# Will this change to a Trainium2 kernel pass its check?

The kernel runs 3 model parts in a row (pythia410, gru, glmedge) on the 8 cores of one Trainium2 chip. It is written with Tile and Bass and kept as a source tree under src/, which a build step joins into one file. The check builds it, runs it in the instruction-level simulator with the race detector on, and compares the outputs with a reference. The source before the change passes.

## The change

~~~diff
--- a/src/common/exchange.py
+++ b/src/common/exchange.py
@@ -18,4 +18,8 @@
         for i in range(min(self.k, self.depth)):
             turns = (self.k - i - 1) // self.depth + 1
             lane.wait((self.sent[i], inc * turns), (self.arrive[i], 16 * turns))
+def hello(tc, lanes):
+    heard, told = tc.alloc_semaphore("hello"), tc.alloc_semaphore("hello_told")
+    ins = lanes.pool.eng.remote_sem_update_broadcast(heard, told)
+    return (heard, ins.ins.remote_sem_inc()), (told, ins.ins.local_sem_inc())
 
--- /dev/null
+++ b/src/common/sections.py
@@ -0,0 +1,13 @@
+import re
+def touched(nc, before, tensors):
+    body = [i for b in nc.m.functions[0].blocks for i in b.instructions][before:]
+    names = {n for i in body for n in re.findall(r"@([\w/]+?)_set", str(i))}
+    return [t[:] if len(t.shape) < 2 else t[(slice(None),) * len(t.shape)] for t in tensors if t.name in names]
+def count(nc):
+    return sum(len(b.instructions) for b in nc.m.functions[0].blocks)
+def close(lanes, fin):
+    for lane in (lanes.pe, lanes.act, lanes.dve, lanes.pool, lanes.sp):
+        if lane.n:
+            lane.wait((lane.sem, lane.n))
+        lane.eng.nop().then_inc(fin, 1)
+
--- a/src/gru/loads.py
+++ b/src/gru/loads.py
@@ -1,10 +1,10 @@
 from src.common.names import P, bass
-def vectors(v, stream, i):
+def vectors(v, stream, i, pid):
     for name in ("g_m", "b_m", "b_mup", "b_o", "b_mdown"):
         v.load(stream, "g_" + name, i[name][:])
+    for g in range(3):
+        v.load(stream, f"g_b_in{g}", i["b_in"][bass.ds(pid * P + g * 1024, P)])
 def recurrent(m, stream, i, pid):
-    b = i["b_in"].rearrange("(o c) -> o c", o=1)
-    m.brow_in = [stream.load(m.brow[:, g, :], b[:, bass.ds(pid * P + g * 1024, P)]) for g in range(3)]
     m.h0_in = [stream.load(m.h0[:, 0:8, :], i["h0"].rearrange("b (k p) -> b k p", p=P)),
                stream.load(m.h0[:, 8, :], i["h0"][:, bass.ds(pid * P, P)])]
     for w, k in (("win", "w_in"), ("wbk", "w_back")):
--- a/src/gru/mlp.py
+++ b/src/gru/mlp.py
@@ -71,6 +71,6 @@
     r = act.mark(act.eng.copy(m.rows[0:n, :], out))
     bank.free = (r,)
     dst = y1d[s0 * B:s1 * B, :].rearrange("p (r c) -> p r c", c=P)
-    m.rows_in, m.rows_sent = X.rows1.gather(dst, m.rows[0:n, :], "R p c -> S p R c", r)
+    m.rows_in[s0], m.rows_sent = X.rows1.gather(dst, m.rows[0:n, :], "R p c -> S p R c", r)
     yield 0.07
 
--- a/src/gru/plan.py
+++ b/src/gru/plan.py
@@ -4,7 +4,7 @@
 def table():
     gates = [(k, (P, B), F32) for k in ("rb", "nt", "z", "u", "v", "w", "state")]
     return [("win", (P, KT, 3, P), BF16), ("wbk", (P, KT, 3, P), BF16), ("wo", (P, KT, P), BF16), ("wup", (P, KT, 2 * P), BF16),
-            ("wdn", (P, 2 * KT, P), BF16), ("brow", (1, 3, P), BF16), ("h0", (B, 9, P), BF16), ("hT", (P, STEPS + 1, KT, B), BF16),
+            ("wdn", (P, 2 * KT, P), BF16), ("bcol", (P, 3, B), BF16), ("h0", (B, 9, P), BF16), ("hT", (P, STEPS + 1, KT, B), BF16),
             ("th", (P, 2 * B), F32), ("mine", (P, 2, B), BF16), *gates, ("bup", (P, 2), F32),
             ("x1", (P, STEPS * B), F32), ("x1b", (P, P), BF16), ("xa", (P, KT, P), BF16), ("cc", (P, KT, P), BF16),
             ("sq", (P, KT, P), BF16), ("rs", (P, 3, P), F32), ("hid", (P, 2, P), BF16), ("hg", (P, CORES, 2, P), BF16),
@@ -14,5 +14,6 @@
     m = SimpleNamespace(**t)
     m.bank_free, m.sent, m.state_in, m.th_free, m.h_in = [None] * 2, [None] * 2, None, None, {}
     m.x1b_sent = m.hid_sent = m.rows_sent = m.yg_sent = None
+    m.rows_in = {}
     return m, end
 
--- a/src/gru/prepare.py
+++ b/src/gru/prepare.py
@@ -2,8 +2,12 @@
 from src.common.pe import chain, turn
 from src.common.fold import fold
 from src.gru.config import B, KT
-def state(L, m, k, ring):
+def state(L, m, v, k, ring):
     pe, dve = L.pe, L.dve
+    dve.wait(v.ready)
+    for g in range(3):
+        ins = dve.eng.tensor_copy(m.bcol[:, g, :], v.bf16(f"g_b_in{g}").to_broadcast([P, B]))
+    m.bcol_in = dve.mark(ins)
     bank = ring.take(pe)
     pe.wait(k.ready, *m.h0_in)
     out = bank.bf16(BF16, 9, B)
--- a/src/gru/steps.py
+++ b/src/gru/steps.py
@@ -2,12 +2,12 @@
 from src.gru.config import B, KT
 def drive(L, m, k, xg, xg_in, s):
     pe, bank = L.pe, m.banks[s % 2]
-    pe.wait(xg_in[s // 2], m.bank_free[s % 2], *m.brow_in, *m.win_in, k.ready)
+    pe.wait(xg_in[s // 2], m.bank_free[s % 2], m.bcol_in, *m.win_in, k.ready)
     for g in range(3):
-        out = bank.f32(4, B)[:, g, :]
-        pe.eng.matmul(out, m.brow[0:1, g, :], k.ones[0:1, 0:B], start=(g == 0), stop=False)
+        if g == 0:
+            pe.eng.matmul(bank.f32(3 * B), k.ident[:], m.bcol[:].rearrange("p g b -> p (g b)"), start=True, stop=False)
         for i in range(KT):
-            pe.eng.matmul(out, m.win[:, i, g, :], xg[:, i, s * B:(s + 1) * B], start=False, stop=False)
+            pe.eng.matmul(bank.f32(4, B)[:, g, :], m.win[:, i, g, :], xg[:, i, s * B:(s + 1) * B], start=False, stop=False)
         yield 0.3
 def step(L, m, X, s):
     pe, act, dve = L.pe, L.act, L.dve
--- a/src/main.py
+++ b/src/main.py
@@ -4,9 +4,10 @@
 from src.common import consts
 from src.common.arena import SIZE, Arena
 from src.common.banks import Ring, all_banks
-from src.common.exchange import Channel
+from src.common.exchange import Channel, hello
 from src.common.lanes import Lanes
 from src.common.names import BF16, F32, P
+from src.common.sections import close, count, touched
 from src.common.stream import Stream
 from src.common.vectors import Vectors
 from src.common.vectors import table as vector_table
@@ -35,15 +36,31 @@
         print("arena end", at, "of", SIZE)
         banks = all_banks(nc, stack)
         w.ring, w.g.banks = Ring(banks[0:6]), banks[6:8]
-        with tc.tile_critical(name="all"):
-            w.L = L = Lanes(tc)
-            w.S, w.Q = Stream(tc, L.sp, "w", 16), Stream(tc, L.act, "v", 12)
-            w.X = SimpleNamespace(**{n: Channel(tc, L, n, d) for n, d in CHANNELS.items()})
-            w.v = Vectors(w.k)
-            w.k.ready = consts.make(L, w.k)
-            schedule.everything(w)
-            for ch in vars(w.X).values():
-                ch.settle(L.pool)
-        for o, d in zip(outs, (w.y0d, w.y1d, w.y2d)):
-            nc.sync.dma_start(out=o[:, :], in_=d[:, :])
+        tensors = [r.t for r in banks] + [t for m in (w.k, w.p, w.g, w.e) for t in vars(m).values() if hasattr(t, "manual_sbuf_range")]
+        store(tc, w, outs, schedule.parts(w), tensors + [w.y0d, w.y1d, w.y2d])
+def start(tc, w):
+    w.L = L = Lanes(tc)
+    w.S, w.Q = Stream(tc, L.sp, "w", 16), Stream(tc, L.act, "v", 12)
+    w.X = SimpleNamespace(**{n: Channel(tc, L, n, d) for n, d in CHANNELS.items()})
+    w.v = Vectors(w.k)
+    w.hello = hello(tc, L)
+    w.k.ready = consts.make(L, w.k)
+def store(tc, w, outs, parts, tensors):
+    fin, more = tc.alloc_semaphore("fin"), True
+    while more:
+        done, before = {}, count(tc.nc)
+        with tc.tile_critical(done=done):
+            if not hasattr(w, "L"):
+                start(tc, w)
+            rows, marks = next(parts)
+            more = rows[-1][2] != outs[rows[-1][0]].shape[0] or rows[-1][0] != 2
+            w.L.pool.wait(*marks)
+            if not more:
+                for ch in vars(w.X).values():
+                    ch.settle(w.L.pool)
+                w.L.pool.wait(*w.hello)
+            close(w.L, fin)
+            done[fin, 5] = touched(tc.nc, before, tensors)
+        for n, first, last in rows:
+            tc.nc.sync.dma_start(out=outs[n][first:last, :], in_=(w.y0d, w.y1d, w.y2d)[n][first:last, :])
 
--- a/src/pythia410/ln.py
+++ b/src/pythia410/ln.py
@@ -1,5 +1,4 @@
 from src.common.names import ALU, BF16, P
-from src.common.norms import rsqrt
 from src.common.pe import turn
 from src.pythia410.config import EPS, KT, D
 def norm(L, m, k, ring, X, j):
@@ -12,8 +11,12 @@
     dve.wait(a)
     a = dve.mark(e.bn_aggr(m.mv[0:n, j, :], m.st[0:n, j].rearrange("p a s -> p (a s)")))
     dve.wait(a)
-    _, r = rsqrt(dve, dve, m.rs[0:n, j:j + 1], m.mv[0:n, j, 1:2], EPS, [m.sc[0:n, i, j:j + 1] for i in range(3)])
-    dve.wait(r)
+    a = dve.mark(e.tensor_scalar(m.rs[0:n, j:j + 1], m.mv[0:n, j, 1:2], EPS, None, op0=ALU.add))
+    dve.wait(a)
+    a = dve.mark(e.reciprocal(m.rs[0:n, j:j + 1], m.rs[0:n, j:j + 1]))
+    act.wait(a)
+    a = act.mark(act.eng.sqrt(m.rs[0:n, j:j + 1], m.rs[0:n, j:j + 1]))
+    dve.wait(a)
     a = dve.mark(e.tensor_scalar(m.xh[0:n, j, :], x, m.mv[0:n, j, 0:1], m.rs[0:n, j:j + 1], op0=ALU.subtract, op1=ALU.mult))
     yield 0.0
     bank = ring.take(pe)
@@ -27,6 +30,12 @@
         m.xs_in[c] = act.mark(act.eng.copy(m.xs[:, c], tx[:, :, 32 * i:32 * i + 32]))
     bank.free = (m.xs_in[c],)
     yield 0.3
+def warm(L, k, ring):
+    bank = ring.take(L.pe)
+    L.pe.wait(k.ready)
+    for _ in range(24):
+        ins = L.pe.eng.matmul(bank.f32(4, P), k.ident[:], k.ones[:].unsqueeze(1).to_broadcast([P, 4, P]), start=True, stop=True)
+    bank.free = (L.pe.mark(ins),)
 def send(m, X, c, *after):
     m.land_in[c], _ = X.xhat.gather(m.land[:, c % 3], m.xs[:, c], "R p k t -> S p R k t", m.xs_in[c], *after)
 def spread(L, m, c):
--- a/src/pythia410/plan.py
+++ b/src/pythia410/plan.py
@@ -5,7 +5,7 @@
     return [("land", (P, 3, CORES, KT, 32), BF16, (0, 3)), ("xT1", (P, KT, CH), BF16, (0, 3)), ("xT0", (P, KT, CH), BF16), ("wqkv", (P, KT, 384), BF16), ("wup", (P, KT, 512), BF16), ("xb", (P, 2, 2, CH), BF16), ("sq", (P, 2, 2, CH), BF16), ("tn", (P, 2, 2, CH), BF16)]
 def back():
     return [("bqkv", (P, 6, 64), F32), ("brow", (1, 3, P), BF16), ("bup", (P, 4), F32), ("bout", (P, 1), F32),
-            ("vecb", (P, 38), BF16), ("vec", (P, 38), F32), ("cs", (P, 2, 8, NT), BF16), ("st", (P, 2, 2, 6), F32), ("mv", (P, 2, 2), F32), ("rs", (P, 2), F32), ("sc", (P, 3, 2), F32),
+            ("vecb", (P, 38), BF16), ("vec", (P, 38), F32), ("cs", (P, 2, 8, NT), BF16), ("st", (P, 2, 2, 6), F32), ("mv", (P, 2, 2), F32), ("rs", (P, 2), F32), 
             ("fr", (P, 2, 4, 16), F32), ("m4", (P, 2, 4, 4, 8), F32), ("qb", (P, 2, 4, 64), BF16),
             ("wdn", (P, 4, D), BF16), ("wo", (P, D), BF16), ("qk", (66, 4, T), BF16), ("va", (P, NT, 2, 65), BF16),
             ("mx", (P, 2, 2, 4), F32), ("nm", (P, 2, 2), BF16), ("xs", (P, CHUNKS, KT, 32), BF16), ("pT", (P, 4, NT, P), BF16, (1, 5)), ("rc", (P, 2, 2), F32),
--- a/src/schedule.py
+++ b/src/schedule.py
@@ -11,7 +11,7 @@
 from src.gru.config import GROUPS
 from src.pythia410 import attend, loads, prepare
 from src.pythia410.down import down
-from src.pythia410.ln import norm, send, spread
+from src.pythia410.ln import norm, send, spread, warm
 from src.pythia410.qkv import qkv
 from src.pythia410.total import total
 from src.pythia410.up import up
@@ -23,29 +23,31 @@
     loads.vectors(p, Q, w.pi)
     loads.small(p, Q, w.pi)
     loads.up_weights(p, S, w.pi)
-    loads.down_weights(p, S, w.pi)
-    A, B, C = norm(L, p, k, ring, w.X, 0), norm(L, p, k, ring, w.X, 1), qkv(L, p, k, ring, 0)
+    A, B, C, U = norm(L, p, k, ring, w.X, 0), norm(L, p, k, ring, w.X, 1), qkv(L, p, k, ring, 0), up(L, p, ring, 0)
+    warm(L, k, ring)
     run(A)
     for c in range(3):
         send(p, w.X, c)
+    S.lane.wait(p.land_in[0])
+    loads.down_weights(p, S, w.pi)
     prepare.qkv(L, p, k, ring)
     prepare.angles(L, p, k, ring)
+    next(B)
+    prepare.up(L, p, ring)
     run(spread(L, p, 0))
-    next(C)
-    next(C)
-    prepare.up(L, p, ring)
-    run(C)
+    for stage in (C, C, U, C, U, C, U):
+        next(stage)
     prepare.constants(L, p, k)
-    run(spread(L, p, 1), up(L, p, ring, 0), B, attend.peaks(L, p, k, ring, 0), attend.peaks(L, p, k, ring, 1))
+    run(spread(L, p, 1), U, B, attend.peaks(L, p, k, ring, 0), attend.peaks(L, p, k, ring, 1))
 def others(w):
     L, k, v, g, e = w.L, w.k, w.v, w.g, w.e
     e_prepare.tables(L, e)
-    g_loads.vectors(v, w.S, w.gi)
+    g_loads.vectors(v, w.S, w.gi, w.pid)
     e_loads.vectors(v, w.S, w.ei)
     e_loads.angles(e, w.S, w.ei)
     yield 0.0
     v.turn(L, w.ring.take(L.pe), k.ident, k.ready)
-    yield from g_prepare.state(L, g, k, w.ring)
+    yield from g_prepare.state(L, g, v, k, w.ring)
     yield from e_prepare.rotation(L, e, k)
 def front(w, c):
     L, p, ring = w.L, w.p, w.ring
@@ -100,15 +102,15 @@
     yield from e_attend.soft(L, e, k, ring)
     yield from e_attend.mix(L, e, ring, w.X)
     yield from output(L, e, k, ring, w.X, w.pid, w.y2d)
-def everything(w):
+def parts(w):
     S, p, g, e = w.S, w.p, w.g, w.e
-    begin(w)
-    g_loads.recurrent(g, S, w.gi, w.pid)
-    loads.columns(p, S, w.pi, w.pid)
     C, G, R, K, E, M = close(w), gru_steps(w), gru_rows(w), glm_keys(w), glm(w), g_prepare.mlp(w.L, g, w.v, w.ring)
     T = late_sends(w)
     def both(c):
         return [(back(w, c), backs(c)), (front(w, c + 1), fronts(c + 1))]
+    begin(w)
+    g_loads.recurrent(g, S, w.gi, w.pid)
+    loads.columns(p, S, w.pi, w.pid)
     phase(both(0), [(others(w), (5, 8, 9, 10))])
     g_loads.mlp(g, S, w.gi)
     phase(both(1), [(C, (5, 7)), (T, (6,)), (K, (8, 15)), (G, (11, 11.2, 11.4, 12, 12.5)), (M, (14,))])
@@ -118,8 +120,12 @@
     e_loads.q_weights(e, S, w.ei, p.xT_in[4], p.xT_done[3])
     phase(both(3), [(G, (0, 0.2, 0.4, 1, 1.5)), (R, (0, 2)), (R, (4, 9, 11, 15)), (C, (5, 7)), (G, (11, 11.2, 11.4, 12, 12.5))])
     e_loads.out_weights(e, S, w.ei, p.xT_done[4])
+    yield [(0, 0, 768), (1, 0, 64)], [p.rows_in[2], g.rows_in[0]]
     phase([(back(w, 4), backs(4))],
           [(R, (0, 1)), (G, (0, 0.2, 0.4, 1, 1.5)), (C, (5, 6)), (E, (2, 3, 3, 3, 3, 3, 3, 3, 5, 5.5, 6, 7, 8)), (R, (4, 7, 8, 10)), (G, (8, 8.2, 8.4, 9, 9.5))])
-    phase([], [(R, (0, 1)), (E, (0, 1, 1)), (G, (2, 2, 2, 2, 2)), (C, (2.5,)), (R, (3, 4, 5, 6, 7, 8)), (E, (3, 3.5, 4, 5, 6, 7)), (C, (3.5, 6))])
+    phase([], [(R, (0, 1)), (E, (0, 1, 1)), (G, (2, 2, 2, 2, 2)), (C, (2.5,))])
+    yield [(0, 768, 1024), (1, 64, 320)], [p.rows_in[3], g.rows_in[3]]
+    phase([], [(R, (3, 4, 5, 6, 7, 8)), (E, (3, 3.5, 4, 5, 6, 7)), (C, (3.5, 6))])
     run(C, G, K, R, E)
+    yield [(0, 1024, 1280), (1, 320, 512), (2, 0, 48)], []
 
~~~

## Review

The change splits one tile_critical block into several in src/main.py and yields parts from src/schedule.py. How does the source before the change build the critical block, the tensors and the final stores?

~~~text
$ cat -n src/main.py | sed -n '1,70p'
1	from contextlib import ExitStack
2	from types import SimpleNamespace
3	from src import schedule
4	from src.common import consts
5	from src.common.arena import SIZE, Arena
6	from src.common.banks import Ring, all_banks
7	from src.common.exchange import Channel
8	from src.common.lanes import Lanes
9	from src.common.names import BF16, F32, P
10	from src.common.stream import Stream
11	from src.common.vectors import Vectors
12	from src.common.vectors import table as vector_table
13	from src.glmedge import config as e_config
14	from src.glmedge import plan as e_plan
15	from src.gru import config as g_config
16	from src.gru import plan as g_plan
17	from src.pythia410 import config as p_config
18	from src.pythia410 import plan as p_plan
19	CHANNELS = dict(xhat=5, part=2, odd=4, rows=5, state=2, x1=2, hid=2, yg=1, rows1=5, mix=1, y2=1)
20	def input_shard_spec():
21	    return p_config.spec() | g_config.spec() | e_config.spec()
22	def tile_stack_pythia410_gru_glmedge_kernel(tc, ins, outs):
23	    nc = tc.nc
24	    w = SimpleNamespace(pid=nc.partition_id())
25	    w.pi, w.gi, w.ei = ({n.removeprefix(c): a for n, a in ins.items() if n.startswith(c)} for c in (p_config.N, g_config.N, e_config.N))
26	    w.y0d, w.y1d, w.y2d = (nc.dram_tensor(f"y{n}_rows", list(o.shape), BF16) for n, o in enumerate(outs))
27	    base = -(-nc.sbuf_base // 32) * 32
28	    with nc.sbuf_tensor("arena", [P, SIZE // 2], BF16), ExitStack() as stack:
29	        A = Arena(nc, base)
30	        fixed, at = A.table("k", consts.table() + vector_table(), 0)
31	        w.k = SimpleNamespace(**fixed)
32	        w.p, _, at = p_plan.place(A, at)
33	        w.g, at = g_plan.place(A, at)
34	        w.e, at = e_plan.place(A, at)
35	        print("arena end", at, "of", SIZE)
36	        banks = all_banks(nc, stack)
37	        w.ring, w.g.banks = Ring(banks[0:6]), banks[6:8]
38	        with tc.tile_critical(name="all"):
39	            w.L = L = Lanes(tc)
40	            w.S, w.Q = Stream(tc, L.sp, "w", 16), Stream(tc, L.act, "v", 12)
41	            w.X = SimpleNamespace(**{n: Channel(tc, L, n, d) for n, d in CHANNELS.items()})
42	            w.v = Vectors(w.k)
43	            w.k.ready = consts.make(L, w.k)
44	            schedule.everything(w)
45	            for ch in vars(w.X).values():
46	                ch.settle(L.pool)
47	        for o, d in zip(outs, (w.y0d, w.y1d, w.y2d)):
48	            nc.sync.dma_start(out=o[:, :], in_=d[:, :])
~~~

src/main.py shows a single tile_critical block (line 38), settling at lines 45-46 and final stores at lines 47-48, outside the block. In src/common/vectors.py, does the table hold names such as g_b_in0, and where is v.ready set?

~~~text
$ cat -n src/common/vectors.py | sed -n '1,40p'
1	from src.common.names import BF16, F32, P
2	from src.common.pe import turn
3	ROWS = 80
4	def table():
5	    return [("rows", (P, P), BF16), ("col", (P, ROWS), F32), ("colb", (P, ROWS), BF16)]
6	class Vectors:
7	    def __init__(self, t):
8	        self.t, self.at, self.n, self.marks = t, {}, 0, []
9	    def load(self, stream, name, src):
10	        n = src.shape[0] // P
11	        self.marks.append(stream.load(self.t.rows[self.n:self.n + n, :], src.rearrange("(k p) -> k p", p=P)))
12	        self.at[name] = self.n
13	        self.n += n
14	    def turn(self, L, bank, ident, ready):
15	        pe, dve = L.pe, L.dve
16	        pe.wait(ready, *self.marks)
17	        out = bank.bf16(BF16, self.n)
18	        m = pe.mark(turn(pe, out, self.t.rows[0:self.n, :], ident))
19	        dve.wait(m)
20	        dve.mark(dve.eng.tensor_copy(self.t.col[:, 0:self.n], out))
21	        self.ready = dve.mark(dve.eng.tensor_copy(self.t.colb[:, 0:self.n], out))
22	        bank.free = (self.ready,)
23	    def f32(self, name, k=0, n=1):
24	        return self.t.col[:, self.at[name] + k:self.at[name] + k + n]
25	    def bf16(self, name, k=0, n=1):
26	        return self.t.colb[:, self.at[name] + k:self.at[name] + k + n]
~~~

src/common/vectors.py takes any name, one row per 128 values, and its columns col and colb are ROWS = 80 wide; ready is set by turn at line 21. In which phases of src/schedule.py do the totals, rows and steps run, relative to the three new yields?

~~~text
$ cat -n src/schedule.py | sed -n '76,130p'
76	def gru_steps(w):
77	    for s in range(8):
78	        yield from steps.drive(w.L, w.g, w.k, w.p.xg, w.p.xg_in, s)
79	        yield from steps.step(w.L, w.g, w.X, s)
80	def gru_rows(w):
81	    L, g, ring = w.L, w.g, w.ring
82	    for s0, s1 in GROUPS:
83	        yield from g_mlp.project(L, g, w.v, ring, w.X, w.p.odd, s0, s1)
84	        yield from g_mlp.norm(L, g, w.k, ring, s0, s1)
85	        yield from g_mlp.widen(L, g, ring, w.X, s0, s1)
86	        yield from g_mlp.narrow(L, g, w.v, w.k, ring, w.X, w.y1d, w.e.yg[:], s0, s1)
87	def glm_keys(w):
88	    for q in range(2):
89	        e_loads.keys(w.e, w.S, w.ei, q)
90	    for q in range(6):
91	        yield from e_prepare.keys(w.L, w.e, w.k, w.ring, q)
92	        if q < 4:
93	            e_loads.keys(w.e, w.S, w.ei, q + 2)
94	def glm(w):
95	    L, e, k, ring = w.L, w.e, w.k, w.ring
96	    yield from e_project.rms(L, e, w.v, k, ring, w.pid, w.g.yg_in)
97	    yield from e_project.project(L, e, ring)
98	    yield from e_project.rotate(L, e, k, ring)
99	    yield from e_attend.scores(L, e, k, ring)
100	    yield from e_attend.soft(L, e, k, ring)
101	    yield from e_attend.mix(L, e, ring, w.X)
102	    yield from output(L, e, k, ring, w.X, w.pid, w.y2d)
103	def everything(w):
104	    S, p, g, e = w.S, w.p, w.g, w.e
105	    begin(w)
106	    g_loads.recurrent(g, S, w.gi, w.pid)
107	    loads.columns(p, S, w.pi, w.pid)
108	    C, G, R, K, E, M = close(w), gru_steps(w), gru_rows(w), glm_keys(w), glm(w), g_prepare.mlp(w.L, g, w.v, w.ring)
109	    T = late_sends(w)
110	    def both(c):
111	        return [(back(w, c), backs(c)), (front(w, c + 1), fronts(c + 1))]
112	    phase(both(0), [(others(w), (5, 8, 9, 10))])
113	    g_loads.mlp(g, S, w.gi)
114	    phase(both(1), [(C, (5, 7)), (T, (6,)), (K, (8, 15)), (G, (11, 11.2, 11.4, 12, 12.5)), (M, (14,))])
115	    e_loads.values(e, S, w.ei)
116	    phase(both(2), [(G, (0, 0.2, 0.4, 1, 1.5)), (K, (3, 8, 13, 16)), (R, (4, 9, 11, 15)), (C, (5, 7)), (T, (6,)), (G, (11, 11.2, 11.4, 12, 12.5))])
117	    e_loads.kv_weights(e, S, w.ei)
118	    e_loads.q_weights(e, S, w.ei, p.xT_in[4], p.xT_done[3])
119	    phase(both(3), [(G, (0, 0.2, 0.4, 1, 1.5)), (R, (0, 2)), (R, (4, 9, 11, 15)), (C, (5, 7)), (G, (11, 11.2, 11.4, 12, 12.5))])
120	    e_loads.out_weights(e, S, w.ei, p.xT_done[4])
121	    phase([(back(w, 4), backs(4))],
122	          [(R, (0, 1)), (G, (0, 0.2, 0.4, 1, 1.5)), (C, (5, 6)), (E, (2, 3, 3, 3, 3, 3, 3, 3, 5, 5.5, 6, 7, 8)), (R, (4, 7, 8, 10)), (G, (8, 8.2, 8.4, 9, 9.5))])
123	    phase([], [(R, (0, 1)), (E, (0, 1, 1)), (G, (2, 2, 2, 2, 2)), (C, (2.5,)), (R, (3, 4, 5, 6, 7, 8)), (E, (3, 3.5, 4, 5, 6, 7)), (C, (3.5, 6))])
124	    run(C, G, K, R, E)
~~~

The new yields of parts() fall before the phase at line 121, between the two halves of line 123, and after line 124. What do Channel's gather, swap and settle increment and wait for, and can the new hello counts reach the ones that settle waits for?

~~~text
$ cat -n src/common/exchange.py | sed -n '1,30p'
1	class Channel:
2	    def __init__(self, tc, lanes, name, depth=2):
3	        self.pool, self.depth, self.k = lanes.pool, depth, 0
4	        self.arrive = [tc.alloc_semaphore(f"{name}_arrive{i}") for i in range(depth)]
5	        self.sent = [tc.alloc_semaphore(f"{name}_sent{i}") for i in range(depth)]
6	    def gather(self, dst, src, pattern, *after):
7	        return self._send(dst, src, dict(repeat=pattern), after)
8	    def swap(self, dst, src, pattern, *after):
9	        return self._send(dst, src, dict(rearrange=pattern), after)
10	    def _send(self, dst, src, how, after):
11	        g, (turn, i) = self.pool.eng, divmod(self.k, self.depth)
12	        self.k += 1
13	        self.pool.wait(*after)
14	        ins = g.remote_dma_broadcast_einops(dst, src, remote_sem=self.arrive[i], local_sem=self.sent[i], **how)
15	        return (self.arrive[i], 16 * (turn + 1)), (self.sent[i], g.remote_dma_broadcast_local_sem_inc * (turn + 1))
16	    def settle(self, lane):
17	        inc = self.pool.eng.remote_dma_broadcast_local_sem_inc
18	        for i in range(min(self.k, self.depth)):
19	            turns = (self.k - i - 1) // self.depth + 1
20	            lane.wait((self.sent[i], inc * turns), (self.arrive[i], 16 * turns))
~~~

exchange.py counts 16 per arrival on its own semaphores, apart from hello. The splitting of the critical block depends on Tile. Which pages in docs/ explain done and the border of a critical section?

~~~text
$ grep -rnE 'done=|tile_critical|critical section' docs
(library or docs, not printed)
~~~

The grep pointed to docs page 02-tile.md, on critical sections. Which rules does it set for section entry and exit, for what must be listed in done, for waits reaching across sections, and for semaphore increments that nobody lists?

~~~text
$ cat -n docs/trainium-docs/programming-models/02-tile.md | sed -n '116,178p'
(library or docs, not printed)
~~~

Lines 118-178 leave several orders in a section with done to the kernel. The page refers on to an item 13 about transfers. What do the remaining items ask of remote DMAs, handshakes and signals?

~~~text
$ cat -n docs/trainium-docs/programming-models/02-tile.md | sed -n '179,200p'
(library or docs, not printed)
~~~

The new stores wait on p.rows_in[2] for rows 0-768, three chunks on separate semaphores. How does src/pythia410/total.py set rows_in and order one chunk's send behind the previous?

~~~text
$ cat -n src/pythia410/total.py | sed -n '1,60p'
1	from src.common.names import ACT, ALU, BF16, CORES, P
2	from src.common.pe import turn
3	from src.pythia410.config import CH
4	def total(L, m, k, ring, X, c, y0d):
5	    pe, act, dve = L.pe, L.act, L.dve
6	    bank = ring.take(pe)
7	    s = bank.f32(CH)
8	    pe.wait(m.xc_in, m.recv_in[c])
9	    for j in range(2):
10	        pe.eng.matmul(s[:, j * P:(j + 1) * P], m.xc[:, 2 * c + j, :], k.ident[:], start=(j == 0), stop=False)
11	    for i in range(CORES):
12	        ins = pe.eng.matmul(s, k.ident[:], m.recv[:, i, :], start=False, stop=(i == CORES - 1))
13	    a = pe.mark(ins)
14	    if c < 4:
15	        dve.wait(a)
16	        o = dve.mark(dve.eng.tensor_scalar(m.odd[:, c, :], s[:, 1:CH:2], m.bout[:], None, op0=ALU.add))
17	        m.xg_in[c], m.odd_sent = X.odd.gather(m.xg[:, :, c * P:(c + 1) * P], m.odd[:, c, :], "R p t -> S p R t", o)
18	        act.wait(o)
19	    act.wait(a, m.y_read)
20	    y = act.mark(act.eng.activation(m.y0T[:], s, ACT.Identity, bias=m.bout[:]))
21	    bank.free = (y,)
22	    yield 1.1
23	    bank = ring.take(pe)
24	    pe.wait(y)
25	    out = bank.bf16(BF16, 2, P)
26	    for j in range(2):
27	        ins = turn(pe, out[:, j, :], m.y0T[:, j * P:(j + 1) * P], k.ident)
28	    m.y_read = b = pe.mark(ins)
29	    act.wait(b, m.rows_sent)
30	    r = act.mark(act.eng.copy(m.rowsT[:], out))
31	    bank.free = (r,)
32	    dst = y0d[2 * c * P:(2 * c + 2) * P, :].rearrange("(j p) (r c) -> p j r c", p=P, c=P)
33	    m.rows_in[c], m.rows_sent = X.rows.gather(dst, m.rowsT[:], "R p j c -> S p j R c", r)
34	    yield 0.13
~~~

total.py decides the first output's arrivals. For the second output, the section before the store of rows 64-320 waits, of the groups' arrivals, for that of the group starting at step 3 alone. Does src/gru/mlp.py wait for rows_sent before each new send, and which tiles and marks does its narrow stage use?

~~~text
$ cat -n src/gru/mlp.py | sed -n '1,78p'
1	from src.common.names import ACT, ALU, P
2	from src.common.norms import rsqrt
3	from src.common.pe import chain
4	from src.gru.config import B, EPS, KT
5	def project(L, m, v, ring, X, odd, s0, s1):
6	    pe, dve, n = L.pe, L.dve, (s1 - s0) * B
7	    bank = ring.take(pe)
8	    pe.wait(m.h_in[s1], m.wo_in)
9	    out = bank.f32(s1 - s0, B)
10	    done = pe.mark(chain(pe, out, [(m.wo[:, i, :], m.hT[:, s0 + 1:s1 + 1, i, :]) for i in range(KT)]))
11	    dve.wait(done, v.ready, m.x1b_sent)
12	    x, x1 = odd.rearrange("p c t -> p (c t)")[:, s0 * B:s1 * B], m.x1[:, s0 * B:s1 * B]
13	    a = dve.mark(dve.eng.scalar_tensor_tensor(m.x1b[:, 0:n], bank.f32(n), v.f32("g_b_o"), x, op0=ALU.add, op1=ALU.add))
14	    b = dve.mark(dve.eng.scalar_tensor_tensor(x1, bank.f32(n), v.f32("g_b_o"), x, op0=ALU.add, op1=ALU.add))
15	    bank.free = (b,)
16	    m.xa_in, m.x1b_sent = X.x1.gather(m.xa[:, :, 0:n], m.x1b[:, 0:n], "R p t -> S p R t", a)
17	    yield 8 * (0.004 + n * 0.00047)
18	def norm(L, m, k, ring, s0, s1):
19	    pe, act, dve, n = L.pe, L.act, L.dve, (s1 - s0) * B
20	    bank = ring.take(pe)
21	    pe.wait(m.xa_in, k.ready)
22	    a = pe.mark(chain(pe, bank.f32(n), [(k.avg[:], m.xa[:, i, 0:n]) for i in range(KT)]))
23	    c, sq = m.cc[:, :, 0:n], m.sq[:, :, 0:n]
24	    dve.wait(a)
25	    a = dve.mark(dve.eng.tensor_tensor(c, m.xa[:, :, 0:n], bank.f32(n).unsqueeze(1).to_broadcast([P, KT, n]), op=ALU.subtract))
26	    bank.free = (a,)
27	    act.wait(a)
28	    b = act.mark(act.eng.square(sq, c))
29	    yield 8 * (0.004 + n * 0.00047)
30	    bank = ring.take(pe)
31	    pe.wait(b)
32	    b = pe.mark(chain(pe, bank.f32(n), [(k.avg[:], m.sq[:, i, 0:n]) for i in range(KT)]))
33	    dve.wait(b)
34	    read, r = rsqrt(dve, dve, m.rs[:, 2, 0:n], bank.f32(n), EPS, [m.rs[:, i, 0:n] for i in range(3)])
35	    bank.free = (read,)
36	    dve.wait(r)
37	    m.norm_in = dve.mark(dve.eng.tensor_tensor(sq, c, m.rs[:, 2, 0:n].unsqueeze(1).to_broadcast([P, KT, n]), op=ALU.mult))
38	    yield 8 * (0.004 + n * 0.00047)
39	def widen(L, m, ring, X, s0, s1):
40	    pe, act, n = L.pe, L.act, (s1 - s0) * B
41	    bank = ring.take(pe)
42	    pe.wait(m.norm_in, m.wup_ready)
43	    out = bank.f32(2, n)
44	    for u in range(2):
45	        ins = chain(pe, out[:, u, :], [(m.wup[:, i, u * P:(u + 1) * P], m.sq[:, i, 0:n]) for i in range(KT)])
46	    a = pe.mark(ins)
47	    act.wait(a, m.hid_sent)
48	    for u in range(2):
49	        ins = act.eng.activation(m.hid[:, u, 0:n], out[:, u, :], ACT.Relu, bias=m.bup[:, u:u + 1])
50	    a = act.mark(ins)
51	    bank.free = (a,)
52	    m.hg_in, m.hid_sent = X.hid.gather(m.hg[:, :, :, 0:n], m.hid[:, :, 0:n], "R p u t -> S p R u t", a)
53	    yield 16 * (0.004 + n * 0.00047)
54	def narrow(L, m, v, k, ring, X, y1d, yg, s0, s1):
55	    pe, act, dve, n = L.pe, L.act, L.dve, (s1 - s0) * B
56	    bank = ring.take(pe)
57	    pe.wait(m.hg_in, m.wdn_in)
58	    a = pe.mark(chain(pe, bank.f32(n), [(m.wdn[:, i, :], m.hg[:, i // 2, i % 2, 0:n]) for i in range(2 * KT)]))
59	    dve.wait(a, m.yg_sent, *getattr(m, "y1b_read", ()))
60	    y = dve.mark(dve.eng.scalar_tensor_tensor(m.y1b[:, 0:n], bank.f32(n), v.f32("g_b_mdown"), m.x1[:, s0 * B:s1 * B], op0=ALU.add, op1=ALU.add))
61	    bank.free = (y,)
62	    if s0 == 0:
63	        m.yg_in, m.yg_sent = X.yg.gather(yg, m.y1b[:, 0:48], "R p t -> S p R t", y)
64	    yield 16 * (0.004 + n * 0.00047)
65	    bank = ring.take(pe)
66	    pe.wait(y)
67	    out = bank.t[:, :].bitcast(m.y1b.dtype)[0:n, 0:P]
68	    b = pe.mark(pe.eng.transpose(out, m.y1b[:, 0:n], k.ident[:]))
69	    m.y1b_read = (b,)
70	    act.wait(b, m.rows_sent)
71	    r = act.mark(act.eng.copy(m.rows[0:n, :], out))
72	    bank.free = (r,)
73	    dst = y1d[s0 * B:s1 * B, :].rearrange("p (r c) -> p r c", c=P)
74	    m.rows_in, m.rows_sent = X.rows1.gather(dst, m.rows[0:n, :], "R p c -> S p R c", r)
75	    yield 0.07
~~~

Line 29 of total.py and line 70 of mlp.py wait for the previous rows_sent before the next copy, so earlier chunks are likely ordered through the senders. Next is the bias matmul, which now covers the 3*B columns of all three gates at once. What do the remaining lines of src/gru/steps.py read and write in that bank, and do bank_free and the fourth column stay guarded?

~~~text
$ cat -n src/gru/steps.py | sed -n '1,60p'
1	from src.common.names import ACT, ALU
2	from src.gru.config import B, KT
3	def drive(L, m, k, xg, xg_in, s):
4	    pe, bank = L.pe, m.banks[s % 2]
5	    pe.wait(xg_in[s // 2], m.bank_free[s % 2], *m.brow_in, *m.win_in, k.ready)
6	    for g in range(3):
7	        out = bank.f32(4, B)[:, g, :]
8	        pe.eng.matmul(out, m.brow[0:1, g, :], k.ones[0:1, 0:B], start=(g == 0), stop=False)
9	        for i in range(KT):
10	            pe.eng.matmul(out, m.win[:, i, g, :], xg[:, i, s * B:(s + 1) * B], start=False, stop=False)
11	        yield 0.3
12	def step(L, m, X, s):
13	    pe, act, dve = L.pe, L.act, L.dve
14	    e, q = dve.eng, m.banks[s % 2].f32(4, B)
15	    pe.wait(m.h_in[s], *m.wbk_in)
16	    for g in range(3):
17	        for i in range(KT):
18	            ins = pe.eng.matmul(q[:, (0, 1, 3)[g], :], m.wbk[:, i, g, :], m.hT[:, s, i, :], start=False, stop=(g == 2 and i == KT - 1))
19	    done = pe.mark(ins)
20	    yield 0.8
21	    act.wait(done, m.th_free)
22	    t = act.mark(act.eng.activation(m.th[:], q[:, 0:2, :].rearrange("p a b -> p (a b)"), ACT.Tanh, scale=0.5))
23	    dve.wait(t)
24	    a = dve.mark(e.scalar_tensor_tensor(m.rb[:], m.th[:, 0:B], 1.0, q[:, 3, :], op0=ALU.add, op1=ALU.mult))
25	    dve.wait(a)
26	    a = dve.mark(e.scalar_tensor_tensor(m.rb[:], m.rb[:], 0.5, q[:, 2, :], op0=ALU.mult, op1=ALU.add))
27	    m.bank_free[s % 2] = a
28	    act.wait(a)
29	    n = act.mark(act.eng.activation(m.nt[:], m.rb[:], ACT.Tanh))
30	    z = dve.mark(e.tensor_scalar(m.z[:], m.th[:, B:2 * B], 0.5, 0.5, op0=ALU.mult, op1=ALU.add))
31	    dve.wait(z)
32	    m.th_free = dve.mark(e.tensor_scalar(m.u[:], m.z[:], -1.0, 1.0, op0=ALU.mult, op1=ALU.add))
33	    v = dve.mark(e.tensor_tensor(m.v[:], m.z[:], m.state[:], op=ALU.mult))
34	    dve.wait(n, m.th_free)
35	    w = dve.mark(e.tensor_tensor(m.w[:], m.nt[:], m.u[:], op=ALU.mult))
36	    dve.wait(w, v, m.sent[s % 2])
37	    out = dve.mark(e.tensor_tensor(m.mine[:, s % 2, :], m.w[:], m.v[:], op=ALU.add))
38	    dve.mark(e.tensor_tensor(m.state[:], m.w[:], m.v[:], op=ALU.add))
39	    m.h_in[s + 1], m.sent[s % 2] = X.state.gather(m.hT[:, s + 1], m.mine[:, s % 2, :], "R p t -> S p R t", out)
40	    yield 0.0
~~~

steps.py settles the accumulation and keeps bank_free before the start. The three chunks of rows still hang on what rows_sent proves. What does the library say of local_sem?

~~~text
$ grep -rnE 'def remote_sem_inc|remote_sem_inc\b.*(total|count|wait)|local_sem.*(sent|deliver|complete|landed|written|reads|arriv)|manual_sbuf_range|def remote_sem_update_broadcast|def local_sem_inc' lib/concourse
(library or docs, not printed)
~~~

The grep pointed to tile.py line 740, and the sense of the local semaphore stays open. The heaviest open point is whether a raised local semaphore shows that the data landed on the other cores. What do the lines on local_sem in lib/concourse/tile.py say of it?

~~~text
$ grep -rnE 'local_sem|landed|delivered' lib/concourse/tile.py
(library or docs, not printed)
~~~

rows_sent is counted on another semaphore than the arrivals (exchange.py line 15), and nothing printed shows that it proves that chunks 0 and 1 arrived. The counts of hello, Stream's slots and ring order between sends stay unread. Does the check report the unordered rows?

## Verdict

1. The change cuts one tile_critical section into three and stores finished rows between them. It also reorders start-up, replaces brow by bcol and rsqrt by reciprocal and sqrt.
2. Bias: v.ready precedes bcol, bcol_in precedes drive; vectors.py's col and colb are 80 wide, but the row total was not read. The start stays behind bank_free. Likely closed.
3. Each awaited mark belongs to a send already issued, so no cycle was found.
4. Stores: before, settle waited for each arrival semaphore of each channel ahead of the stores. Now the first store reads y0d rows 0-768, written by chunks 0, 1 and 2, but of their arrivals Pool waits for p.rows_in[2] alone. Channel rows has depth 5, so each chunk has its own arrival semaphore. The second section's store of y1d reads rows 64-320, and of y1d's arrivals Pool waits in that section for g.rows_in[3] alone.
5. The senders' rows_sent wait is on another semaphore than the arrivals (exchange.py line 15), and nothing printed shows that it covers them. Nothing read orders those arrivals with the stores. This weighs most.
6. Open: ring order between sends, hello's counts, arena aliases, Stream slots.

Forecast: data race.

## The check

~~~text
tile_stack_pythia410_gru_glmedge.py: 39 modules, 1266 lines
E   concourse.bass_interp.WorkerRaceCondition: Worker process crashed during simulation: 6 (exit code 1), 8 (exit code 1)
E   Worker 6 raised bass_rust.RaceCondition: Multi-core race on y0_rows: prior op issued by core 6, current op issued by core 5 (detected on core 5)
E   READ(y0_rows) without proper synchronization with prior op WRITE(y0_rows) that updates rows_arrive0 to 2, but this READ only waited on rows_arrive0 >= 0. The current op is SDMA packets on HWDGE queue of SP (qSPDynamicHW) engines 0,1,2,3,4,5,6,7,8,9,10,11,12,13,14,15 (#50 on engine 0).
E   Prior Instruction I-1111 :  PL RemoteDMABroadcastHostgenTriggerAnt wait:S[lane_act]>=39 out=[dt.bfloat16@y0_rows_set:[[1, 1], [1, 262144]]] in=[dt.bfloat16@timed_kernel/p_rowsT_146_set:[[256, 128], [1, 256]]] contiguous_bytes=256 remote_sem=157 remote_sem_name=rows_arrive0 local_sem_update=SyncUpdate(sync_type='semaphore', id=162, ant_name='rows_sent0', update_mode='sem-add-imm', update_value=16, update_reg=None) src_stride_d=0 src_stride_i=262144 src_stride_j=256 dst_stride_s=256 dst_stride_i=2048 dst_stride_j=262144 dim_i=128 dim_j=2 dst_shared=False cce=0 cce_dtype=0 replica_group_size=8 port_peer_only=False  layer=timed_kernel
E   Current Instruction I-2671 :  SP DMACopy wait:S[Pool_sequencer_88]>=3 out=[dt.bfloat16@out_0_set:[[24576, 32], [1, 24576]]] in=[dt.bfloat16@y0_rows_set:[[24576, 32], [1, 24576]]] queue=qSPDynamicHW mode=Copy oob_is_err=True cce_op=AluOpType.bypass single_packet=False ant_dge_precooked=False  update:S[DMAHW0_88]+=16 layer=timed_kernel
E   Prior WRITE AP: PhysicalAccessPattern(ap=[[131072, 2], [1024, 128], [1, 128]], offset=768, dtype=dt.bfloat16, dynamic_ap_info=None, memref='y0_rows', memsetref='y0_rows_set', shape_register=None, bass_ap=None)
E   Current READ AP: PhysicalAccessPattern(ap=[[24576, 32], [1, 24576]], offset=0, dtype=dt.bfloat16, dynamic_ap_info=None, memref='y0_rows', memsetref='y0_rows_set', shape_register=None, bass_ap=None)
E   Shadow view of prior WRITE:702
E   Shadow view of current READ:1318
E   Prior Instruction Traceback:
E     File "test_sim_stack_pythia410_gru_glmedge.py", line 1161, in test_tile_stack_pythia410_gru_glmedge
E       _rtest()
E     File "test_sim_stack_pythia410_gru_glmedge.py", line 867, in test_tile_stack_pythia410_gru_glmedge
E       _ret = tile_stack_pythia410_gru_glmedge_kernel(tc, ins, outs)
E     File "src/main.py:40, in tile_stack_pythia410_gru_glmedge_kernel
E       store(tc, w, outs, schedule__parts(w), tensors + [w.y0d, w.y1d, w.y2d])
E     File "src/main.py:55, in store
E       rows, marks = next(parts)
E     File "src/schedule.py:116, in schedule__parts
E       common_weave__phase(both(1), [(C, (5, 7)), (T, (6,)), (K, (8, 15)), (G, (11, 11.2, 11.4, 12, 12.5)), (M, (14,))])
E     File "src/common/weave.py:10, in common_weave__phase
E       clock += next(due.pop(0)[2], 0.0)
E     File "src/schedule.py:77, in schedule__close
E       yield from pythia410_total__total(w.L, w.p, w.k, w.ring, w.X, c, w.y0d)
E     File "src/pythia410/total.py:33, in pythia410_total__total
E       m.rows_in[c], m.rows_sent = X.rows.gather(dst, m.rowsT[:], "R p j c -> S p j R c", r)
E     File "src/common/exchange.py:7, in gather
E       return self._send(dst, src, dict(repeat=pattern), after)
E     File "src/common/exchange.py:14, in _send
E       ins = g.remote_dma_broadcast_einops(dst, src, remote_sem=self.arrive[i], local_sem=self.sent[i], **how)
E     File "concourse/bass.py", line 830, in remote_dma_broadcast_einops
E   Current Instruction Traceback:
E     File "test_sim_stack_pythia410_gru_glmedge.py", line 1161, in test_tile_stack_pythia410_gru_glmedge
E       _rtest()
E     File "test_sim_stack_pythia410_gru_glmedge.py", line 867, in test_tile_stack_pythia410_gru_glmedge
E       _ret = tile_stack_pythia410_gru_glmedge_kernel(tc, ins, outs)
E     File "src/main.py:40, in tile_stack_pythia410_gru_glmedge_kernel
E       store(tc, w, outs, schedule__parts(w), tensors + [w.y0d, w.y1d, w.y2d])
E     File "src/main.py:65, in store
E       tc.nc.sync.dma_start(out=outs[n][first:last, :], in_=(w.y0d, w.y1d, w.y2d)[n][first:last, :])
E   caused by RuntimeError: in instruction I-2671: OpDebugInfo(OpDebugInfoData { op_name: None, tensorizer_id: None, filename: Some("tile_stack_pythia410_gru_glmedge.py"), lineno: Some(1266), bass_funcname: Some("store"), kernel_name: Some("test_tile_stack_pythia410_gru_glmedge:timed_kernel"), 
E   (The other workers' errors are in this exception's `raised`, and on stderr.)
1 failed
~~~

## Finding the cause

The message answers that the read of y0_rows on core 5 had waited for rows_arrive0 only at >= 0, as feared in step 5. The yields of src/schedule.py hand over the marks that Pool waits for. Which lines of the changed tree name rows_in, and in which exact form do the first two yields stand?

~~~text
$ grep -rnE rows_in src
src/gru/mlp.py:74:    m.rows_in[s0], m.rows_sent = X.rows1.gather(dst, m.rows[0:n, :], "R p c -> S p R c", r)
src/gru/plan.py:17:    m.rows_in = {}
src/schedule.py:123:    yield [(0, 0, 768), (1, 0, 64)], [p.rows_in[2], g.rows_in[0]]
src/schedule.py:127:    yield [(0, 768, 1024), (1, 64, 320)], [p.rows_in[3], g.rows_in[3]]
src/pythia410/total.py:33:    m.rows_in[c], m.rows_sent = X.rows.gather(dst, m.rowsT[:], "R p j c -> S p j R c", r)
src/pythia410/plan.py:27:    m.part_in, m.part_sent, m.mix_in, m.recv_in, m.y_read, m.rows_sent, m.xg_in, m.rows_in = {}, None, {}, {}, None, None, {}, {}
~~~

The rows_in lines give the form of the first two yields; the third names no rows_in. Worker 8 also crashed and its text is not in the message above. Does check.log show other races, on which tensors and semaphores, than the one on y0_rows with rows_arrive0?

~~~text
$ grep -rnE 'RaceCondition|without proper synchronization|SemaphoreRace|[Ww]arning' check.log
37:bass_rust.RaceCondition: Multi-core race on y0_rows: prior op issued by core 7, current op issued by core 7 (detected on core 7)
103:bass_rust.RaceCondition: Multi-core race on y0_rows: prior op issued by core 6, current op issued by core 5 (detected on core 5)
165:E   concourse.bass_interp.WorkerRaceCondition: Worker process crashed during simulation: 6 (exit code 1), 8 (exit code 1)
166:E   Worker 6 raised bass_rust.RaceCondition: Multi-core race on y0_rows: prior op issued by core 6, current op issued by core 5 (detected on core 5)
167:E   READ(y0_rows) without proper synchronization with prior op WRITE(y0_rows) that updates rows_arrive0 to 2, but this READ only waited on rows_arrive0 >= 0. The current op is SDMA packets on HWDGE queue of SP (qSPDynamicHW) engines 0,1,2,3,4,5,6,7,8,9,10,11,12,13,14,15 (#50 on engine 0).
~~~

check.log lines 37 and 103 show races on y0_rows detected on cores 7 and 5, workers 8 and 6, and line 167 names rows_arrive0 for worker 6; lines 123 and 127 of src/schedule.py hold the marks. Both yields leave out arrivals of rows they store. Does the check pass once each store's section waits for the arrival of every chunk that it reads?

The race detector names the SP copy from y0_rows to out_0 (src/main.py line 65) against a remote write of y0_rows that raises rows_arrive0; the reader had waited for rows_arrive0 >= 0. The write is chunk 0, sent at src/pythia410/total.py line 33. The first store reads rows 0-768, chunks 0, 1 and 2, but the yield at src/schedule.py line 123 hands Pool p.rows_in[2] alone of their arrivals, and channel rows, depth 5, gives each chunk its own arrival semaphore. The wait for rows_sent at line 29 of total.py is on another semaphore than these arrivals. Before the change, settle waited for each arrival ahead of the stores. Line 127 has the same gap: y1d rows 64-320 come from the groups at 1 and 3, and g.rows_in[1] is missing.

~~~diff
--- a/src/schedule.py
+++ b/src/schedule.py
@@ -120,11 +120,11 @@
     e_loads.q_weights(e, S, w.ei, p.xT_in[4], p.xT_done[3])
     phase(both(3), [(G, (0, 0.2, 0.4, 1, 1.5)), (R, (0, 2)), (R, (4, 9, 11, 15)), (C, (5, 7)), (G, (11, 11.2, 11.4, 12, 12.5))])
     e_loads.out_weights(e, S, w.ei, p.xT_done[4])
-    yield [(0, 0, 768), (1, 0, 64)], [p.rows_in[2], g.rows_in[0]]
+    yield [(0, 0, 768), (1, 0, 64)], [p.rows_in[0], p.rows_in[1], p.rows_in[2], g.rows_in[0]]
     phase([(back(w, 4), backs(4))],
           [(R, (0, 1)), (G, (0, 0.2, 0.4, 1, 1.5)), (C, (5, 6)), (E, (2, 3, 3, 3, 3, 3, 3, 3, 5, 5.5, 6, 7, 8)), (R, (4, 7, 8, 10)), (G, (8, 8.2, 8.4, 9, 9.5))])
     phase([], [(R, (0, 1)), (E, (0, 1, 1)), (G, (2, 2, 2, 2, 2)), (C, (2.5,))])
-    yield [(0, 768, 1024), (1, 64, 320)], [p.rows_in[3], g.rows_in[3]]
+    yield [(0, 768, 1024), (1, 64, 320)], [p.rows_in[3], g.rows_in[1], g.rows_in[3]]
     phase([], [(R, (3, 4, 5, 6, 7, 8)), (E, (3, 3.5, 4, 5, 6, 7)), (C, (3.5, 6))])
     run(C, G, K, R, E)
     yield [(0, 1024, 1280), (1, 320, 512), (2, 0, 48)], []
~~~

The race on y0_rows should go away, since Pool meets each chunk's arrival before it raises fin, and the matching gap on y1_rows should close as well. The last store stays behind settle. The check likely passes; hello's counts and later sections have not been seen to run to the end.

~~~text
tile_stack_pythia410_gru_glmedge.py: 39 modules, 1266 lines
Relative error of output 0 in the simulator: 3.752e-03
Relative error of output 1 in the simulator: 5.029e-03
Relative error of output 2 in the simulator: 5.997e-03
1 passed
~~~

The fix was run again with one part left out at a time (lines of the changed kernel):
- src/schedule.py:123: needed; without it: E   concourse.bass_interp.WorkerRaceCondition: Worker process crashed during simulation: 1 (exit code 1), 3 (exit code 1), 6 (exit code 1)
- src/schedule.py:127: needed; without it: E   concourse.bass_interp.WorkerRaceCondition: Worker process crashed during simulation: 1 (exit code 1), 2 (exit code 1), 3 (exit code 1), 4 (exit code 1), 5 (exit code 1), 6 (exit code 1), 7 (exit c

## Why

The first store, SP's copy from y0_rows to out_0 (src/main.py line 65), reads rows 0-768, which chunks 0, 1 and 2 of src/pythia410/total.py fill. Channel rows has depth 5, so each chunk raises its own arrival semaphore, but of these the yield at src/schedule.py line 123 gave Pool p.rows_in[2] alone. The race detector reported the copy against chunk 0's remote write, with rows_arrive0 waited for only at >= 0. Adding the missing arrivals at lines 123 and 127 made the check pass; leaving out either line's change brought back a WorkerRaceCondition. Those runs do not isolate p.rows_in[0] from p.rows_in[1]; their printed parts name no tensor.

In these runs, stores of gathered rows held behind waits for the arrival of every chunk they read, and failed where, of several chunks, only the latest one's was awaited.

Read before the verdict: src/main.py:1-70, src/common/vectors.py:1-40, src/schedule.py:76-130, src/common/exchange.py:1-30, docs/trainium-docs/programming-models/02-tile.md:116-178, docs/trainium-docs/programming-models/02-tile.md:179-200, src/pythia410/total.py:1-60, src/gru/mlp.py:1-78, src/gru/steps.py:1-60.
